# Will this change to a Trainium2 kernel pass its check?

The kernel runs 3 model parts in a row (qformer, siglip, santa) on the 8 cores of one Trainium2 chip. It is written with Tile and Bass and kept as a source tree under src/, which a build step joins into one file. The check builds it, runs it in the instruction-level simulator with the race detector on, and compares the outputs with a reference. The source before the change passes.

## The change

~~~diff
--- a/src/common/consts.py
+++ b/src/common/consts.py
@@ -1,17 +1,20 @@
+from concourse import mybir
 import ml_dtypes
 import numpy as np
 from src.common.arena import BF, F32
 class Consts:
     def __init__(self, k, put):
-        self.id32, self.ident = put("id32", [128, 128], F32), put("ident", [128, 128], BF)
-        self.ones = put("ones", [128, 128], BF)
+        self.ones, self.ident = put("ones", [128, 128], BF), put("ident", [128, 128], BF)
         self.epses = put("epses", [128, 2], F32)
-    def tables(self, nc):
+    def identity(self, k, s, ones):
+        s.pool.wait(ones)
+        how = dict(pattern=[[1, 128]], base=0, channel_multiplier=-1, compare_op=mybir.AluOpType.is_equal, fill=0.0)
+        s.pool.did(k.nc.gpsimd.affine_select(out=self.ident[:], in_=self.ones[:], **how))
+    def masks(self, nc):
         rows = np.zeros((8, 128), np.float32)
         rows[0::2, :64] = 1.0
         rows[1::2, 64:] = 1.0
-        half = nc.inline_tensor(rows.astype(ml_dtypes.bfloat16), name="half")
-        return nc.inline_tensor(np.eye(128, dtype=np.float32), name="eye"), half
+        return nc.inline_tensor(rows.astype(ml_dtypes.bfloat16), name="half")
     def fill(self, k, s):
         nc, pool = k.nc, s.pool
         for view, value in ((self.epses[:, 0:1], 1e-5), (self.epses[:, 1:2], 1e-6)):
--- a/src/common/setup.py
+++ b/src/common/setup.py
@@ -3,21 +3,15 @@
 from src.qformer import load as qformer_load
 def setup(k, p):
     nc, c, act, sp, take = k.nc, k.consts, k.nc.scalar, k.nc.sync, k.stream.take
-    eye, half = c.tables(nc)
+    half = c.masks(nc)
     with Section(k, "tokens") as s:
-        sem = take()
-        act.dma_start(out=c.id32[:], in_=eye[:, :]).then_inc(sem, 16)
-        s.counted(sem, 16, c.id32)
-        a = s.dve.did(nc.vector.memset(c.ones[:], 1.0))
-        b = s.dve.did(nc.vector.memset(k.warm.source[:], 1.0))
-        s.hand(c.ones, a)
-        s.hand(k.warm.source, b)
-        nc.vector.wait_ge(sem, 16)
-        s.dve.did(nc.vector.tensor_copy(c.ident[:], c.id32[:]))
-        for t, queue, (view, source) in zip(p.x_nat, (act, act, sp), qformer_load.tokens(k, p)):
+        for t, (view, source) in zip(p.x_nat, qformer_load.tokens(k, p)):
             sem = take()
-            queue.dma_start(out=view, in_=source).then_inc(sem, 16)
+            act.dma_start(out=view, in_=source).then_inc(sem, 16)
             s.counted(sem, 16, t)
+        ones = s.dve.did(nc.vector.memset(c.ones[:], 1.0))
+        s.dve.did(nc.vector.memset(k.warm.source[:], 1.0))
+        c.identity(k, s, ones)
     k.act_pid = act.partition_id()
     for t, view, source in qformer_load.value_weights(k, p):
         k.stream.load(t, (view, source), queue=act)
--- a/src/qformer/load.py
+++ b/src/qformer/load.py
@@ -33,7 +33,7 @@
     return [(p.w_v, p.w_v[:], blocks(k, "w_v")[:, :, own]), (p.row_v, p.row_v[:], k.ins["qformer_b_v"][own].unsqueeze(0))]
 def first(k, p, st):
     x = k.ins["qformer_x"]
-    src = k.ins["qformer_mem"].rearrange("(t p) f -> p t f", p=128)
+    src = k.ins["qformer_mem"].rearrange("(p t) f -> p t f", t=4)
     for t, cols in zip(p.mem_nat, (slice(0, 768), slice(768, 1408))):
         st.load(t, (t[:], src[:, :, cols]))
     st.load(p.x_own, (p.x_own[0:12, :], x[bass.ds(k.pid * 12, 12), :]), (p.x_own[12:32, :], x[bass.ds(k.pid * 20 + 96, 20), :]))
--- a/src/qformer/self_attention.py
+++ b/src/qformer/self_attention.py
@@ -12,8 +12,7 @@
     vps = a.bank(6)[:, 0:256].rearrange("p (t c) -> p t c", c=128)
     m = pe.did(chain(nc, kps, [(p.w_k[:, j, :], p.xT[:, j, :]) for j in range(6)]))
     n = pe.did(chain(nc, qps, [(p.w_q[:, j, :], p.xT[:, j, :]) for j in range(6)]))
-    turned = k.stack.turn(k, s, 6)
-    s.hand(6, turned)
+    turned = k.stack.turn(k, s, 7)
     for line in (act, s.dve, s.pool):
         line.wait(turned)
     act.wait(m)
@@ -28,13 +27,15 @@
         if t:
             act.wait(m)
             made.append(act.did(nc.scalar.copy(p.v_self[:], vps)))
+            s.hand(6, made[0])
     return keys, units, values, made
 def run(k, s, p, work, beside):
     keys, units, values, made = work
+    values(0)
     units = [(p.qz[:, u, :], p.kT_self[:], [keys, *units[u]]) for u in range(3)]
     groups = heads.whole(lambda t: p.v_self[:, t, :])
     nothing = lambda s: None
-    fill = [nothing, lambda s: values(0), lambda s: values(1), nothing, beside]
+    fill = [nothing, lambda s: values(1), nothing, nothing, beside]
     a = attend(k, s, units, 2, (groups, made), SCALE, SELF, k.attn.views(3, 2), heads.finish(k, s, p), fill)
     s.hand(p.mix_give, a)
 
--- a/src/schedule.py
+++ b/src/schedule.py
@@ -66,30 +66,30 @@
         k.x = Exchanges(k, names, [*p.shared(), *s.shared(), *t.shared(), k.y0_all, k.y1_all])
         setup(k, p)
         qformer_load.first(k, p, st)
+        qformer_load.later_vectors(k, k.stack3)
+        more_vectors(k, "vectors3", k.nc.sync, k.stack3)
+        extra = [*siglip_load.vectors(k, k.stack4), *santa_load.vectors(k, t, k.stack4)]
+        more_vectors(k, "vectors4", k.nc.sync, k.stack4, extra)
         qformer.self_half(k, p)
         st.after(p.mix_got[0])
         qformer_load.cross(k, p, st)
-        qformer_load.later_vectors(k, k.stack3)
-        more_vectors(k, "vectors3", k.nc.sync, k.stack3)
         qformer.first_out(k, p)
         qformer.cross_queries(k, p)
         st.after(p.x[0].all[-1])
         qformer_load.late(k, p, st)
         qformer_load.ffn_weights(k, p, st)
+        santa_load.loads(k, t, st, ("w_k",))
+        siglip_load.out_rest(k, st)
         qformer.cross_half(k, p)
-        extra = [*siglip_load.vectors(k, k.stack4), *santa_load.vectors(k, t, k.stack4)]
-        more_vectors(k, "vectors4", k.nc.sync, k.stack4, extra)
-        siglip_load.out_rest(k, st)
-        santa_load.loads(k, t, st, ("w_k",))
         qformer.second_out(k, p)
         st.after(p.x[1].all[-1])
         siglip_load.loads(k, s, st)
-        siglip_load.up_rest(k, s, st)
         qformer.ffn(k, p)
         pack(k, s)
         st.after(p.y.got[1])
         siglip_load.out_weights(k, s, st, slice(0, 4))
         siglip_load.down_rest(k, s, st)
+        siglip_load.up_rest(k, s, st)
         between(k, p, s)
         st.after(s.x[0].all[1])
         siglip_load.out_weights(k, s, st, slice(4, 8))
@@ -98,12 +98,12 @@
         natural(k, "y0_rows", p.y0T, p.y0, 6, (3,))
         st.after(s.mix_got)
         siglip_load.down_weights(k, s, st)
-        santa_load.loads(k, t, st, ("w_v",))
         siglip.out(k, s)
         st.after(s.x[1].all[1])
         santa_load.cache(k, "k_past", t.k_nat, st)
         for i in range(2):
             santa_load.half(k, st, "w_q", t.w_q, i)
+        santa_load.loads(k, t, st, ("w_v",))
         send(k, "y0", k.y0_all, p.y0, behind=s.x[1].all[1])
         siglip.ffn(k, s)
         santa.turn_keys(k, t)
~~~

## Review

The diff moves the value projections of self attention, turns k.stack on bank 7 instead of 6, and drops the hand of bank 6 after the turn. This look reads that whole file to see which engine waits stand around banks 6 and 7 and how the five fill entries line up. Which tiles and banks do these steps touch, and in what order?

~~~text
$ cat -n src/qformer/self_attention.py | sed -n '1,60p'
1	from concourse import mybir
2	from src.common.attend import attend
3	from src.common.matmul import chain
4	from src.qformer import heads
5	from src.qformer.config import SCALE
6	from src.qformer.plan import SELF
7	ALU = mybir.AluOpType
8	ACT = mybir.ActivationFunctionType
9	def project(k, s, p):
10	    nc, a, pe, act, ones = k.nc, k.arena, s.pe, s.act, k.consts.ones
11	    kps, qps = a.bank(3)[:, 0:256], a.bank(4)[:, 0:256]
12	    vps = a.bank(6)[:, 0:256].rearrange("p (t c) -> p t c", c=128)
13	    m = pe.did(chain(nc, kps, [(p.w_k[:, j, :], p.xT[:, j, :]) for j in range(6)]))
14	    n = pe.did(chain(nc, qps, [(p.w_q[:, j, :], p.xT[:, j, :]) for j in range(6)]))
15	    turned = k.stack.turn(k, s, 6)
16	    s.hand(6, turned)
17	    for line in (act, s.dve, s.pool):
18	        line.wait(turned)
19	    act.wait(m)
20	    keys = act.did(nc.scalar.activation(p.kT_self[:], kps, ACT.Identity, bias=k.col("q_b_k")))
21	    act.wait(heads.mask_bias(k, s, p, k.col("q_b_q"), 0))
22	    m = n
23	    units = heads.queries(k, s, p, qps, m, lambda lo, hi: k.col("q_b_q", parts=hi - lo, start=lo), 0)
24	    made = []
25	    def values(t):
26	        chain(nc, vps[:, t, :], [(p.xT[:, j, 128 * t : 128 * t + 128], p.w_v[:, j, :]) for j in range(6)], stop=False)
27	        m = pe.did(nc.tensor.matmul(vps[:, t, :], lhsT=ones[0:1, :], rhs=p.row_v[:], start=False, stop=True))
28	        if t:
29	            act.wait(m)
30	            made.append(act.did(nc.scalar.copy(p.v_self[:], vps)))
31	    return keys, units, values, made
32	def run(k, s, p, work, beside):
33	    keys, units, values, made = work
34	    units = [(p.qz[:, u, :], p.kT_self[:], [keys, *units[u]]) for u in range(3)]
35	    groups = heads.whole(lambda t: p.v_self[:, t, :])
36	    nothing = lambda s: None
37	    fill = [nothing, lambda s: values(0), lambda s: values(1), nothing, beside]
38	    a = attend(k, s, units, 2, (groups, made), SCALE, SELF, k.attn.views(3, 2), heads.finish(k, s, p), fill)
39	    s.hand(p.mix_give, a)
~~~

Self attention put the value projections and k.stack.turn in bank 6, with an act wait before the copy to p.v_self; those lines do not show what turn writes in its bank. The import on line 2 points to src/common/attend.py. Which fill slots are called where, which banks does attend use, and when are made and the p.v_self groups read?

~~~text
$ cat -n src/common/attend.py | sed -n '1,80p'
1	from concourse import mybir
2	from src.common.arena import BF, F32
3	from src.common.matmul import chain
4	from src.common.warm import BANK
5	ALU = mybir.AluOpType
6	ACT = mybir.ActivationFunctionType
7	class Rings:
8	    def __init__(self, rows, shifted, sums, outputs):
9	        self.rows, self.shifted, self.sums, self.outputs = rows, shifted, sums, outputs
10	    def banks(self):
11	        return [*self.rows, *self.shifted, *self.sums, *self.outputs]
12	def attend(k, s, units, tiles, values, scale, rings, scratch, finish, fill=()):
13	    nc, ones, ident = k.nc, k.consts.ones, k.consts.ident
14	    pe, act, dve = s.pe, s.act, s.dve
15	    diag, pT, maxes, recip = scratch
16	    pieces = -(-tiles // 4)
17	    each = tiles // pieces
18	    groups, value_marks = values
19	    fill, read, turned, exped, freed, summed = list(fill), [], [], [], [], []
20	    def maxima(u):
21	        q, keys, ready = units[u]
22	        pe.wait(*ready)
23	        for c in range(pieces):
24	            i = u * pieces + c
25	            if i >= len(rings.rows):
26	                pe.wait(read[i - len(rings.rows)])
27	            ps = k.arena.bank(rings.rows[i % len(rings.rows)])[:, 0 : 128 * each]
28	            a = pe.did(nc.tensor.matmul(ps, lhsT=q, rhs=keys[:, 128 * each * c : 128 * each * (c + 1)], start=True, stop=True))
29	            dve.wait(a)
30	            read.append(dve.did(nc.vector.tensor_reduce(maxes[:, 2 * u + c : 2 * u + c + 1], ps, mybir.AxisListType.X, ALU.max)))
31	        top, a = maxes[:, 2 * u : 2 * u + 1], read[-1]
32	        if pieces == 2:
33	            dve.wait(a)
34	            a = dve.did(nc.vector.tensor_tensor(top, top, maxes[:, 2 * u + 1 : 2 * u + 2], ALU.max))
35	        dve.wait(a)
36	        turned.append(dve.did(nc.vector.tensor_scalar(diag[:, u, :], ident[:], top, -1.0, ALU.mult, ALU.mult)))
37	    def weights(u):
38	        q, keys, _ = units[u]
39	        pe.wait(turned[u])
40	        for c in range(pieces):
41	            i = u * pieces + c
42	            if i >= len(rings.shifted):
43	                pe.wait(exped[i - len(rings.shifted)])
44	            ps = k.arena.bank(rings.shifted[i % len(rings.shifted)])[:, 0 : 128 * each]
45	            shift = diag[:, u, :].unsqueeze(1).broadcast_to([128, each, 128])
46	            nc.tensor.matmul(ps, lhsT=ones[:], rhs=shift, start=True, stop=False)
47	            for t in range(each):
48	                at = 128 * (each * c + t)
49	                ins = nc.tensor.matmul(ps[:, 128 * t : 128 * t + 128], lhsT=keys[:, at : at + 128], rhs=q, start=False, stop=t == each - 1)
50	            a = pe.did(ins)
51	            act.wait(a)
52	            exped.append(act.did(nc.scalar.activation(pT[:, u, each * c : each * (c + 1), :], ps, ACT.Exp, scale=scale)))
53	    def weigh(u):
54	        if u >= len(rings.sums):
55	            pe.wait(summed[u - len(rings.sums)])
56	        if u >= len(rings.outputs):
57	            pe.wait(freed[u - len(rings.outputs)])
58	        total = k.arena.bank(rings.sums[u % len(rings.sums)])[:, 0:128]
59	        for c in range(pieces):
60	            pe.wait(exped[u * pieces + c])
61	            pairs = [(ones[:], pT[:, u, t, :]) for t in range(each * c, each * (c + 1))]
62	            ins = chain(nc, total, pairs, start=c == 0, stop=c == pieces - 1)
63	        a = pe.did(ins)
64	        r = recip[:, 128 * (u % 4) : 128 * (u % 4) + 128]
65	        act.wait(a)
66	        a = act.did(nc.scalar.activation(r, total, ACT.Ln))
67	        summed.append(a)
68	        act.wait(a)
69	        inverse = act.did(nc.scalar.activation(r, r, ACT.Exp, scale=-1.0))
70	        pe.wait(*value_marks)
71	        o = k.arena.bank(rings.outputs[u % len(rings.outputs)])
72	        for rows, cols, value in groups(u):
73	            ins = chain(nc, o[rows, cols], [(value(t), pT[:, u, t, :]) for t in range(tiles)])
74	        a = pe.did(ins)
75	        freed.append(finish(u, o, r, (inverse, a)))
76	    n, lead = len(units), 1 if len(rings.rows) == 2 else 2
77	    for step in range(n + lead + 1):
78	        if step < n:
79	            maxima(step)
80	        if fill:
~~~

Attend reads p.v_self only after pe.wait on value_marks at line 70, which is the made list, and lines 76 to 80 begin a step loop whose fill call was cut off. Line 4 imports BANK from src.common.warm. This search is for the bank lists, the ring constants and the remaining turn calls. Which numbers are SELF and BANK, and who else uses banks 6 and 7?

~~~text
$ grep -rnE 'BANK\b|Rings\(|SELF\b|\.turn\(|\bbank\(|hand\([67]|fill\.pop|fill\[' src
src/common/turn.py:5:    ps = k.arena.bank(bank, BF)[:, 0 : n * rows].rearrange("p (j r) -> p j r", r=rows)
src/common/turn.py:12:    ps = k.arena.bank(bank, BF)[0:cols, 0 : 128 * n]
src/common/norm.py:23:    mean, var = (k.arena.bank(b)[:, 0:width] for b in (bank, bank + 1))
src/common/norm.py:32:        fill.pop(0)(s)
src/common/norm.py:45:        fill.pop(0)(s)
src/common/norm.py:55:        fill.pop(0)(s)
src/common/norm.py:60:        fill.pop(0)(s)
src/common/halves.py:31:        ps = k.arena.bank(bank)[:, 0 : 32 * self.cuts[-1]]
src/common/warm.py:1:BANK = 7
src/common/warm.py:7:        k.nc.tensor.matmul(k.arena.bank(BANK), lhsT=k.consts.ones[:], rhs=k.warm.source[:], start=True, stop=True)
src/common/arena.py:28:    def bank(self, i, dtype=F32):
src/common/vectors.py:23:        ps = k.arena.bank(bank, BF)[:, 0 : self.rows]
src/common/ffn.py:7:    ps = [k.arena.bank(banks[m])[0:n, 0:256] for m, n in enumerate(blocks)]
src/common/ffn.py:27:        ps = k.arena.bank(banks[turn])[:, 0 : 256 * n]
src/common/out_proj.py:5:    ps = k.arena.bank(bank)[:, 0 : nb * 32].rearrange("p (j t) -> p j t", t=32)
src/common/attend.py:4:from src.common.warm import BANK
src/common/attend.py:27:            ps = k.arena.bank(rings.rows[i % len(rings.rows)])[:, 0 : 128 * each]
src/common/attend.py:44:            ps = k.arena.bank(rings.shifted[i % len(rings.shifted)])[:, 0 : 128 * each]
src/common/attend.py:58:        total = k.arena.bank(rings.sums[u % len(rings.sums)])[:, 0:128]
src/common/attend.py:71:        o = k.arena.bank(rings.outputs[u % len(rings.outputs)])
src/common/attend.py:81:            fill.pop(0)(s)
src/common/attend.py:89:            if bank != BANK:
src/common/carry.py:9:        ps = k.arena.bank(bank)
src/qformer/self_attention.py:6:from src.qformer.plan import SELF
src/qformer/self_attention.py:11:    kps, qps = a.bank(3)[:, 0:256], a.bank(4)[:, 0:256]
src/qformer/self_attention.py:12:    vps = a.bank(6)[:, 0:256].rearrange("p (t c) -> p t c", c=128)
src/qformer/self_attention.py:15:    turned = k.stack.turn(k, s, 6)
src/qformer/self_attention.py:16:    s.hand(6, turned)
src/qformer/self_attention.py:38:    a = attend(k, s, units, 2, (groups, made), SCALE, SELF, k.attn.views(3, 2), heads.finish(k, s, p), fill)
src/qformer/layer.py:15:        self_attention.run(k, s, p, work, lambda s: memory.turn(k, s, p, range(0, 1)))
src/qformer/layer.py:19:        turned = memory.turn(k, s, p, range(1, 6))
src/qformer/layer.py:20:        inputs.turn_own(k, s, p, 3, k.stack2.turn(k, s, 4))
src/qformer/layer.py:40:        k.stack3.turn(k, s, 0)
src/qformer/layer.py:64:        k.stack4.turn(k, s, 5)
src/qformer/plan.py:5:SELF = Rings(rows=(0, 1), shifted=(2, 3), sums=(5,), outputs=(4,))
src/qformer/plan.py:6:CROSS = Rings(rows=(0, 1), shifted=(2, 3), sums=(5,), outputs=(4, 6))
src/qformer/memory.py:28:        ins = k.nc.tensor.matmul(k.arena.bank(KEYS[h]), lhsT=p.w_ck[:, j, 64 * h : 64 * h + 128], rhs=p.memT[:, j, :], start=j == 0, stop=j == 10)
src/qformer/memory.py:31:    ps, bias, give = k.arena.bank(KEYS[h]), k.col(f"q_b_ck{h}"), p.k_give[h]
src/qformer/memory.py:44:        ps = k.arena.bank(bank)[:, 0:384].rearrange("p (t c) -> p t c", c=192)
src/qformer/cross_attention.py:12:    ps = k.arena.bank(3)[:, 0:256]
(54 lines in all)
~~~

SELF uses rows 0 and 1, shifted 2 and 3, sums 5 and outputs 4, and warm.py line 1 sets BANK to 7, the bank that the change gives to k.stack.turn. The list named vectors.py line 23 for a bank view of BF and rows. This look reads vectors.py. What does turn write in its bank, which wait precedes it, and how does the stack get its semaphores and rows?

~~~text
$ cat -n src/common/vectors.py | sed -n '1,60p'
1	from src.common.arena import BF, F32
2	class Stack:
3	    def __init__(self, put, name, rows, dtype=BF):
4	        self.rows, self.used, self.at, self.parts = rows, 0, {}, []
5	        self.raw = put(name + "_raw", [rows, 128], dtype)
6	        self.cols, self.cols16 = put(name + "_cols", [128, rows], F32), put(name + "_cols16", [128, rows], BF)
7	    def add(self, name, src, rows, width=128, start=0, spread=None):
8	        if name not in self.at:
9	            n = 4 if spread else rows
10	            self.at[name] = (self.used, n)
11	            self.used += n
12	        first, step = spread or (0, 1)
13	        r0 = self.at[name][0] + first
14	        assert self.used <= self.rows, name
15	        out = self.raw[r0 : r0 + step * (rows - 1) + 1 : step, start : start + width]
16	        self.parts.append((out, src.rearrange("(r w) -> r w", w=width)))
17	    def reserve(self, name, n):
18	        self.at[name] = (self.used, n)
19	        self.used += n
20	        assert self.used <= self.rows, name
21	        return self.raw[self.used - n : self.used, :]
22	    def turn(self, k, s, bank):
23	        ps = k.arena.bank(bank, BF)[:, 0 : self.rows]
24	        a = s.pe.did(k.nc.tensor.transpose(ps, self.raw[:], k.consts.ident[0 : self.rows, 0 : self.rows]))
25	        s.dve.wait(a)
26	        s.dve.did(k.nc.vector.tensor_copy(self.cols16[:], ps))
27	        return s.dve.did(k.nc.vector.tensor_copy(self.cols[:], ps))
28	class Columns:
29	    def __init__(self, *stacks):
30	        self.stacks = stacks
31	    def find(self, name):
32	        return next((st.cols, *st.at[name]) for st in self.stacks if name in st.at)
33	    def cols(self, name, at, n):
34	        cols, c, _ = self.find(name)
35	        return cols[:, c + at : c + at + n]
36	    def col16(self, name, i):
37	        return next(st.cols16[:, st.at[name][0] + i : st.at[name][0] + i + 1] for st in self.stacks if name in st.at)
38	    def col(self, name, i=0, parts=128, start=0):
39	        cols, c, _ = self.find(name)
40	        return cols[start : start + parts, c + i : c + i + 1]
41	    def wide(self, name, width, lo=0, hi=None):
42	        cols, c, rows = self.find(name)
43	        hi = rows if hi is None else hi
44	        return cols[:, c + lo : c + hi].unsqueeze(2).broadcast_to([128, hi - lo, width])
~~~

The same list pointed to layer.py lines 15 to 64 for the order of memory.turn, the later stacks and self_attention.run. This look reads that file from its start. Which sections open, what do they use before and after the turn of k.stack, and where do warm matmuls stand in relation to it?

~~~text
$ cat -n src/qformer/layer.py | sed -n '1,70p'
1	from concourse import mybir
2	from src.common.ffn import down, up
3	from src.common.lines import Section
4	from src.common.out_proj import project
5	from src.common.warm import warm
6	from src.qformer import cross_attention, inputs, memory, residual, self_attention
7	from src.qformer.config import FF_BLOCKS
8	ALU = mybir.AluOpType
9	def self_half(k, p):
10	    with Section(k, "q_in") as s:
11	        warm(k, 5)
12	        inputs.turn_x(k, s, p)
13	    with Section(k, "q_self") as s:
14	        work = self_attention.project(k, s, p)
15	        self_attention.run(k, s, p, work, lambda s: memory.turn(k, s, p, range(0, 1)))
16	    k.x.scatter("mix0", p.mix_got[0][:], p.mix_give[:])
17	def first_out(k, p):
18	    with Section(k, "q_keys") as s:
19	        turned = memory.turn(k, s, p, range(1, 6))
20	        inputs.turn_own(k, s, p, 3, k.stack2.turn(k, s, 4))
21	        memory.keys(k, s, p, 0, 6, turned)
22	        s.pe.wait(*turned.values())
23	    with Section(k, "q_out0") as s:
24	        ps, a = project(k, s, lambda c: p.w_o[:, c, :], lambda c: p.mix_got[0][:, c, :], 8, 6, 0)
25	        marks = []
26	        fill = [lambda s: memory.keys(k, s, p, 6, 9), lambda s: memory.keys(k, s, p, 9, 12)]
27	        fill += [lambda s: marks.append(memory.keys(k, s, p, 12, 22)), lambda s: memory.keys_out(k, s, p, 1, marks[0])]
28	        residual.close(k, s, p, ps, (a,), ("q_g_a", "q_b_a", None), fill)
29	        memory.keys_out(k, s, p, 0, marks[0])
30	    p.x[0].send(k)
31	    k.x.within_pair("k", p.kT, p.k_give)
32	def cross_queries(k, p):
33	    with Section(k, "q_cross_q") as s:
34	        memory.values(k, s, p, (0,))
35	        cross_attention.query_bias(k, s, p)
36	        memory.values(k, s, p, (1,))
37	        for give in p.v_give:
38	            s.hand(give, (s.act, s.act.n), (s.dve, s.dve.n))
39	        cross_attention.queries(k, s, p)
40	        k.stack3.turn(k, s, 0)
41	        warm(k, 6)
42	    k.x.within_pair("v", p.v, p.v_give)
43	def cross_half(k, p):
44	    with Section(k, "q_cross") as s:
45	        s.act.touch(k.attn.pT, k.attn.recip)
46	        s.dve.touch(k.attn.diag, k.attn.maxes, p.mix_give)
47	        cross_attention.run(k, s, p)
48	        warm(k, 7)
49	    k.x.scatter("mix1", p.mix_got[1][:], p.mix_give[:])
50	def second_out(k, p):
51	    with Section(k, "q_out1") as s:
52	        s.dve.wait(p.b_co.make(k, s, lambda c, j: p.w_co[:, c, 128 * j : 128 * j + 128], 8, "q_b_cv", [(0, 6, 128, "q_b_co", 0)], 3))
53	        s.dve.did(k.nc.vector.tensor_tensor(p.xb[:], p.xb[:], p.b_co.wide(6, 32), ALU.add))
54	        s.dve.settle()
55	        ps, a = project(k, s, lambda c: p.w_co[:, c, :], lambda c: p.mix_got[1][:, c, :], 8, 6, 0)
56	        residual.close(k, s, p, ps, (a,), ("q_g_c", "q_b_c", "q_b_down"), [lambda s: warm(k, 2), lambda s: warm(k, 3)])
57	        p.b_up.make(k, s, lambda j, m: p.w_up[:, j, 128 * m : 128 * m + 128], 6, "q_b_c", [(0, 3, 128, "q_b_up", 0)], 4)
58	        warm(k, 18)
59	        k.nc.scalar.preload_act_table_set("gelu_apprx_tanh_and_others")
60	    p.x[1].send(k)
61	def ffn(k, p):
62	    with Section(k, "q_ffn") as s:
63	        marks = up(k, s, p.w_up, p.x[1], FF_BLOCKS, p.b_up.col, p.hid, (0, 1, 2))
64	        k.stack4.turn(k, s, 5)
65	        down(k, s, p.w_down, p.hid, marks, p.y, 0, FF_BLOCKS, (3, 4))
66	    p.y.send(k, 0)
67	    with Section(k, "q_down") as s:
68	        down(k, s, p.w_down, p.hid, [], p.y, 1, FF_BLOCKS, (6,))
69	        k.nc.scalar.preload_act_table_set("natural_log_exp_and_others")
70	        warm(k, 16)
~~~

Line 25 of vectors.py makes DVE wait for the transpose at line 24, and layer.py lines 10 to 15 put warm(k, 5) in section q_in before q_self opens. Line 3 of layer.py imports Section from src.common.lines. Which waits does a Section place at its start and end, and what do hand, counted, did and touch do with tiles and banks?

~~~text
$ cat -n src/common/lines.py | sed -n '1,80p'
1	import re
2	class Line:
3	    def __init__(self, engine, sem):
4	        self.engine, self.sem, self.n = engine, sem, 0
5	    def did(self, ins):
6	        ins.then_inc(self.sem, 1)
7	        self.n += 1
8	        return self, self.n
9	    def wait(self, *marks):
10	        for line, n in marks:
11	            self.engine.wait_ge(line.sem, n)
12	    def touch(self, *places):
13	        for place in places:
14	            first = [slice(0, 1)] * (len(place.shape) - 1) + [slice(0, 2)]
15	            self.did(self.engine.memzero(place[tuple(first)]))
16	        self.settle()
17	    def settle(self):
18	        if self.n:
19	            self.engine.wait_ge(self.sem, self.n)
20	class Section:
21	    def __init__(self, k, name):
22	        self.k, self.name, self.done, self.handed = k, name, {}, set()
23	        nc = k.nc
24	        engines = {"pe": nc.tensor, "act": nc.scalar, "dve": nc.vector, "pool": nc.gpsimd}
25	        self.pe, self.act, self.dve, self.pool = (Line(e, k.sems[n]) for n, e in engines.items())
26	        self.lines = self.pe, self.act, self.dve, self.pool
27	    def hand(self, tensor, *marks):
28	        tensor = self.k.arena.psum[tensor] if isinstance(tensor, int) else tensor
29	        for line, n in marks:
30	            self.done.setdefault((line.sem, n), []).append(tensor[:])
31	        self.handed.add(tensor.name)
32	    def counted(self, sem, total, *tensors):
33	        self.done[(sem, total)] = [t[:] for t in tensors]
34	        self.handed.update(t.name for t in tensors)
35	    def __enter__(self):
36	        self.guard = self.k.tc.tile_critical(name=self.name, done=self.done)
37	        self.guard.__enter__()
38	        return self
39	    def __exit__(self, kind, value, trace):
40	        if kind is None:
41	            tensors = self.k.arena.tensors
42	            for line in self.lines:
43	                if not line.n:
44	                    continue
45	                body = " ".join(str(i) for i in self.k.nc.cur_bb.bb.instructions if str(i.engine) == str(line.engine.engine))
46	                named = dict.fromkeys(re.findall(r"sym_ap\(([^)]*)\)", body))
47	                rest = [tensors[n][:] for n in named if n in tensors and n not in self.handed]
48	                self.done.setdefault((line.sem, line.n), []).extend(rest)
49	        return self.guard.__exit__(kind, value, trace)
~~~

Lines.py showed that an engine's final count is attached to the tiles its instructions name that were not handed, so after the change c.ones and c.ident get final counts in section tokens; it did not show the entry waits. The diff also moves loads in schedule.py. How are the stacks, the stream and the plans placed there, and what do more_vectors and the st.after calls wait for?

~~~text
$ cat -n src/schedule.py | sed -n '30,109p'
30	        self.siglip_out = a.region("siglip_out", 20736)
31	        self.work = a.region("work", 62 * 1024)
32	        self.last = self.work.again(36 * 1024)
33	class State:
34	    def __init__(self, tc, ins, outs):
35	        self.tc, self.nc, self.ins, self.outs = tc, tc.nc, ins, outs
36	        self.arena = Arena(self.nc)
37	        self.memory = m = Memory(self.arena)
38	        put = m.kept.put
39	        self.sems = {n: tc.alloc_semaphore("line_" + n) for n in ("pe", "act", "dve", "pool")}
40	        self.consts, self.norm, self.attn = Consts(self, put), Norm(put), Scratch(put)
41	        self.stack, self.stack2, self.stack3, self.stack4 = (Stack(put, f"stack{i}", n) for i, n in enumerate((3, 21, 47, 100)))
42	        columns = Columns(self.stack, self.stack2, self.stack3, self.stack4)
43	        self.col, self.wide, self.cols, self.col16 = columns.col, columns.wide, columns.cols, columns.col16
44	        self.stream, self.warm = Stream(self), Warm(put, BF)
45	        self.y0_all = self.nc.dram_tensor("y0_all", [256, 768], BF)
46	        self.y1_all = self.nc.dram_tensor("y1_all", [256, 1152], BF)
47	        self.v_rows = self.nc.dram_tensor("v_rows", [12, 128], BF)
48	        self.w_rest = self.nc.dram_tensor("w_rest", [128, 1152], BF)
49	def between(k, p, s):
50	    with Section(k, "q_end") as sec:
51	        a = qformer.close(k, sec, p)
52	        siglip_residual.enter(k, sec, s, p.y0T, a)
53	    s.x[0].send(k)
54	def last(k, s, t):
55	    with Section(k, "s_end") as sec:
56	        santa_residual.enter(k, sec, t, s.y1T, siglip.close(k, sec, s))
57	    t.h.send(k)
58	    k.x.scatter("t_res", t.res_got[:], t.res_give[:].rearrange("p (s f) -> p s f", s=8))
59	def run(tc, ins, outs):
60	    k = State(tc, ins, outs)
61	    m, st = k.memory, k.stream
62	    p, s, t = QformerPlan(m), SiglipPlan(m), SantaPlan(m)
63	    with tc.manual_schedule():
64	        halves = [*p.x, p.y, *s.x, s.y, t.h]
65	        names = ["k", "v", "mix0", "mix1", "y0", "s_mix", "y1", "t_res", "t_q", "t_mix", "t_y", *[n for h in halves for n in h.names()]]
66	        k.x = Exchanges(k, names, [*p.shared(), *s.shared(), *t.shared(), k.y0_all, k.y1_all])
67	        setup(k, p)
68	        qformer_load.first(k, p, st)
69	        qformer.self_half(k, p)
70	        st.after(p.mix_got[0])
71	        qformer_load.cross(k, p, st)
72	        qformer_load.later_vectors(k, k.stack3)
73	        more_vectors(k, "vectors3", k.nc.sync, k.stack3)
74	        qformer.first_out(k, p)
75	        qformer.cross_queries(k, p)
76	        st.after(p.x[0].all[-1])
77	        qformer_load.late(k, p, st)
78	        qformer_load.ffn_weights(k, p, st)
79	        qformer.cross_half(k, p)
80	        extra = [*siglip_load.vectors(k, k.stack4), *santa_load.vectors(k, t, k.stack4)]
81	        more_vectors(k, "vectors4", k.nc.sync, k.stack4, extra)
82	        siglip_load.out_rest(k, st)
83	        santa_load.loads(k, t, st, ("w_k",))
84	        qformer.second_out(k, p)
85	        st.after(p.x[1].all[-1])
86	        siglip_load.loads(k, s, st)
87	        siglip_load.up_rest(k, s, st)
88	        qformer.ffn(k, p)
89	        pack(k, s)
90	        st.after(p.y.got[1])
91	        siglip_load.out_weights(k, s, st, slice(0, 4))
92	        siglip_load.down_rest(k, s, st)
93	        between(k, p, s)
94	        st.after(s.x[0].all[1])
95	        siglip_load.out_weights(k, s, st, slice(4, 8))
96	        siglip_load.up_weights(k, s, st)
97	        siglip.attention(k, s)
98	        natural(k, "y0_rows", p.y0T, p.y0, 6, (3,))
99	        st.after(s.mix_got)
100	        siglip_load.down_weights(k, s, st)
101	        santa_load.loads(k, t, st, ("w_v",))
102	        siglip.out(k, s)
103	        st.after(s.x[1].all[1])
104	        santa_load.cache(k, "k_past", t.k_nat, st)
105	        for i in range(2):
106	            santa_load.half(k, st, "w_q", t.w_q, i)
107	        send(k, "y0", k.y0_all, p.y0, behind=s.x[1].all[1])
108	        siglip.ffn(k, s)
109	        santa.turn_keys(k, t)
~~~

Schedule.py lines 40 to 41 put consts and stacks in kept memory; lines 87 to 92 showed that pack(k, s) stands after up_rest and before down_rest, and line 48 names a DRAM w_rest. Those lines did not show what more_vectors waits for. What do pack and up_rest read and write, where do santa w_k and w_v lie, and who else uses id32 or mem?

~~~text
$ grep -rnE 'w_rest|_rest\b|def pack|id32|w_k\b.*put|w_v\b.*put|stack4|v_rows|up_nat|\"mem|mem_nat|def more_vectors|\.region\(|\.again\(|identity|warm\(k' src
src/schedule.py:26:        self.kept = a.region("kept", 25 * 1024)
src/schedule.py:27:        self.early = a.region("early", 43520)
src/schedule.py:28:        self.outs = a.region("outs", 24576)
src/schedule.py:29:        self.siglip = a.region("siglip", 29120)
src/schedule.py:30:        self.siglip_out = a.region("siglip_out", 20736)
src/schedule.py:31:        self.work = a.region("work", 62 * 1024)
src/schedule.py:32:        self.last = self.work.again(36 * 1024)
src/schedule.py:41:        self.stack, self.stack2, self.stack3, self.stack4 = (Stack(put, f"stack{i}", n) for i, n in enumerate((3, 21, 47, 100)))
src/schedule.py:42:        columns = Columns(self.stack, self.stack2, self.stack3, self.stack4)
src/schedule.py:47:        self.v_rows = self.nc.dram_tensor("v_rows", [12, 128], BF)
src/schedule.py:48:        self.w_rest = self.nc.dram_tensor("w_rest", [128, 1152], BF)
src/schedule.py:80:        extra = [*siglip_load.vectors(k, k.stack4), *santa_load.vectors(k, t, k.stack4)]
src/schedule.py:81:        more_vectors(k, "vectors4", k.nc.sync, k.stack4, extra)
src/schedule.py:82:        siglip_load.out_rest(k, st)
src/schedule.py:87:        siglip_load.up_rest(k, s, st)
src/schedule.py:92:        siglip_load.down_rest(k, s, st)
src/common/warm.py:5:def warm(k, n):
src/common/setup.py:9:        act.dma_start(out=c.id32[:], in_=eye[:, :]).then_inc(sem, 16)
src/common/setup.py:10:        s.counted(sem, 16, c.id32)
src/common/setup.py:16:        s.dve.did(nc.vector.tensor_copy(c.ident[:], c.id32[:]))
src/common/setup.py:38:        for stack in (k.stack3, k.stack4):
src/common/setup.py:43:def more_vectors(k, name, queue, stack, extra=()):
src/common/consts.py:6:        self.id32, self.ident = put("id32", [128, 128], F32), put("ident", [128, 128], BF)
src/qformer/layer.py:11:        warm(k, 5)
src/qformer/layer.py:41:        warm(k, 6)
src/qformer/layer.py:48:        warm(k, 7)
src/qformer/layer.py:56:        residual.close(k, s, p, ps, (a,), ("q_g_c", "q_b_c", "q_b_down"), [lambda s: warm(k, 2), lambda s: warm(k, 3)])
src/qformer/layer.py:58:        warm(k, 18)
src/qformer/layer.py:64:        k.stack4.turn(k, s, 5)
src/qformer/layer.py:70:        warm(k, 16)
src/qformer/layer.py:75:    fill = [lambda s: warm(k, 2), lambda s: warm(k, 3), lambda s: warm(k, 4)]
src/qformer/plan.py:16:        self.mem_nat = [p("mem_nat0", [128, 4, 768], BF), p("mem_nat1", [128, 4, 640], BF)]
src/qformer/plan.py:18:        self.memT = p("memT", [128, 11, 512], BF)
src/qformer/memory.py:11:        nat, first = (p.mem_nat[0], 0) if hi <= 6 else (p.mem_nat[1], 6)
src/qformer/load.py:37:    for t, cols in zip(p.mem_nat, (slice(0, 768), slice(768, 1408))):
src/santa/layer.py:13:    k.stream.load(k.v_rows, (k.v_rows[:, :], p.v_new[:]), reads=[p.v_new])
src/santa/layer.py:14:    row = k.v_rows[:, :].unsqueeze(0)
src/santa/layer.py:15:    k.stream.load(p.v_nat, (p.v_nat[80:81, :, 3, :], row), reads=[k.v_rows])
src/santa/layer.py:27:        warm(k, 14)
src/santa/layer.py:38:        warm(k, 6)
(70 lines in all)
~~~

The search put id32 in consts.py and setup.py, but its list stopped at 40 of 70 lines; the printed lines hold a call of up_rest, but no definition of pack or up_rest and not the place of the santa weights. It showed setup.py line 38 looping over stack3 and stack4 and more_vectors at line 43. What does that loop write, and which semaphore, section and queue does more_vectors use when it now runs before self_half?

~~~text
$ cat -n src/common/setup.py | sed -n '1,70p'
1	from src.common.lines import Section
2	from src.qformer import heads
3	from src.qformer import load as qformer_load
4	def setup(k, p):
5	    nc, c, act, sp, take = k.nc, k.consts, k.nc.scalar, k.nc.sync, k.stream.take
6	    eye, half = c.tables(nc)
7	    with Section(k, "tokens") as s:
8	        sem = take()
9	        act.dma_start(out=c.id32[:], in_=eye[:, :]).then_inc(sem, 16)
10	        s.counted(sem, 16, c.id32)
11	        a = s.dve.did(nc.vector.memset(c.ones[:], 1.0))
12	        b = s.dve.did(nc.vector.memset(k.warm.source[:], 1.0))
13	        s.hand(c.ones, a)
14	        s.hand(k.warm.source, b)
15	        nc.vector.wait_ge(sem, 16)
16	        s.dve.did(nc.vector.tensor_copy(c.ident[:], c.id32[:]))
17	        for t, queue, (view, source) in zip(p.x_nat, (act, act, sp), qformer_load.tokens(k, p)):
18	            sem = take()
19	            queue.dma_start(out=view, in_=source).then_inc(sem, 16)
20	            s.counted(sem, 16, t)
21	    k.act_pid = act.partition_id()
22	    for t, view, source in qformer_load.value_weights(k, p):
23	        k.stream.load(t, (view, source), queue=act)
24	    with Section(k, "setup") as s:
25	        k.pid = sp.partition_id()
26	        for i, (t, view, source) in enumerate(qformer_load.own_weights(k, p)):
27	            sem = take()
28	            sp.dma_start(out=view, in_=source).then_inc(sem, 16)
29	            s.counted(sem, 16, t)
30	            if i == 1:
31	                sem = take()
32	                for view, source in qformer_load.own_vectors(k, p, k.stack, half):
33	                    sp.dma_start(out=view, in_=source).then_inc(sem, 16)
34	                s.counted(sem, 16 * len(k.stack.parts), k.stack.raw)
35	        act.preload_act_table_set("natural_log_exp_and_others")
36	        c.fill(k, s)
37	        heads.zeros(k, s, p)
38	        for stack in (k.stack3, k.stack4):
39	            s.pool.settle()
40	            s.pool.did(nc.gpsimd.memset(stack.raw[:], 0.0))
41	    qformer_load.norm_vectors(k, k.stack2)
42	    more_vectors(k, "vectors2", act, k.stack2)
43	def more_vectors(k, name, queue, stack, extra=()):
44	    parts, sem = [*stack.parts, *[x for _, *xs in extra for x in xs]], k.stream.take()
45	    with Section(k, name) as s:
46	        for view, source in parts:
47	            queue.dma_start(out=view, in_=source).then_inc(sem, 16)
48	        s.counted(sem, 16 * len(parts), stack.raw, *[t for t, *_ in extra])
~~~

The limited list of the earlier search left pack, up_rest and the santa weights open. This narrower search covers those names, the code that takes stream semaphores and the tiles that the changed loads fill. Where are the rest weights placed and read, where do santa w_k and w_v lie, and what stands between a load and its tile's earlier readers?

~~~text
$ grep -rnE 'k\.w_rest|def (up_rest|down_rest|out_rest|pack|take|after|loads?|half)\b|"(up_rest|w_up_rest|t_w_k|t_w_v|santa_w_k|w_k|w_v|k_nat|v_nat|w_q)"|w_up1|rest\b.*(p|put)\(|self\.w_(k|v|up|rest)\b' src
src/schedule.py:48:        self.w_rest = self.nc.dram_tensor("w_rest", [128, 1152], BF)
src/schedule.py:83:        santa_load.loads(k, t, st, ("w_k",))
src/schedule.py:101:        santa_load.loads(k, t, st, ("w_v",))
src/schedule.py:106:            santa_load.half(k, st, "w_q", t.w_q, i)
src/common/stream.py:11:    def take(self):
src/common/stream.py:14:    def load(self, tensor, *parts, reads=(), run=RUN, queue=None):
src/common/stream.py:24:    def after(self, buffer):
src/qformer/plan.py:13:        self.w_q, self.w_k, self.w_v, self.w_cq = (p(n, [128, 6, 128], BF) for n in ("w_q", "w_k", "w_v", "w_cq"))
src/qformer/plan.py:25:        self.w_up = p("w_up", [128, 6, 384], BF)
src/qformer/load.py:30:    return [(t, t[:], blocks(k, n)[:, :, own]) for n, t in (("w_k", p.w_k), ("w_q", p.w_q))]
src/qformer/load.py:33:    return [(p.w_v, p.w_v[:], blocks(k, "w_v")[:, :, own]), (p.row_v, p.row_v[:], k.ins["qformer_b_v"][own].unsqueeze(0))]
src/santa/plan.py:8:        self.w_k, self.w_v = p("t_w_k", [128, 16, 128], BF), p("t_w_v", [128, 16, 128], BF)
src/santa/plan.py:9:        self.w_q, self.w_o = ([p(f"t_{n}{i}", [128, 8, 256], BF) for i in range(2)] for n in ("w_q", "w_o"))
src/santa/load.py:6:def loads(k, p, st, names, queue=None):
src/santa/load.py:10:def half(k, st, name, pair, i, queue=None):
src/build.py:158:def load(name):
src/siglip/pack.py:2:def pack(k, p):
src/siglip/plan.py:11:        self.w_up = p("s_w_up", [128, 9, 512], BF)
src/siglip/plan.py:15:        self.up_rest, self.down_rest = p("s_up_rest", [128, 9, 208], BF), p("s_down_rest", [104, 2, 1152], BF)
src/siglip/plan.py:31:        self.hid, self.hid_rest = p("s_hid", [128, 4, 256], BF), p("s_hid_rest", [104, 2, 32], BF)
src/siglip/load.py:5:def loads(k, p, st):
src/siglip/load.py:6:    for t, name in zip(p.w_raw, ("w_q", "w_k", "w_v")):
src/siglip/load.py:10:def up_rest(k, p, st):
src/siglip/load.py:12:def down_rest(k, p, st):
src/siglip/load.py:17:def out_rest(k, st):
src/siglip/load.py:19:    out = k.w_rest.rearrange("(h r e) c -> h r e c", h=2, r=8)
src/siglip/load.py:20:    st.load(k.w_rest, *[(out[h], src[h, :, 64:72, :]) for h in range(2)], run=1152)
src/siglip/load.py:25:    rest = [(t[:, 4, :], k.w_rest[:, :])] if cores.stop == 8 else []
src/siglip/load.py:26:    st.load(t, *parts, *rest, reads=[k.w_rest] if rest else ())
~~~

The setup lines showed that the stack3 and stack4 memsets precede both new more_vectors places, and that stack.raw and extra tiles share one counted semaphore; they did not show the tiles in extra. The last search put t_w_k and t_w_v at src/santa/plan.py line 8. In which regions do those weights and the other santa tiles lie?

~~~text
$ cat -n src/santa/plan.py | sed -n '1,50p'
1	from src.common.arena import BF
2	from src.common.carry import Carried
3	from src.common.halves import Gathered
4	CUTS = (0, 8, 16)
5	class Plan:
6	    def __init__(self, m):
7	        p = m.early.again().put
8	        self.w_k, self.w_v = p("t_w_k", [128, 16, 128], BF), p("t_w_v", [128, 16, 128], BF)
9	        self.w_q, self.w_o = ([p(f"t_{n}{i}", [128, 8, 256], BF) for i in range(2)] for n in ("w_q", "w_o"))
10	        p = m.kept.put
11	        self.rows = p("t_rows", [1, 128 + 256], BF)
12	        p = m.outs.again().put
13	        self.k_nat, self.v_nat = p("t_k_nat", [80, 12, 4, 128], BF), p("t_v_nat", [81, 12, 4, 128], BF)
14	        p = m.last.put
15	        self.kT = p("t_kT", [128, 12 * 321 + 48], BF)
16	        self.res_give, self.res_got = p("t_res_give", [128, 16 * 12], BF), p("t_res_got", [128, 8, 24], BF)
17	        self.h = Gathered(p, "t_h", CUTS, 12)
18	        self.q_give, self.q_got = p("t_q_give", [128, 8, 24], BF), p("t_q_got", [128, 16, 24], BF)
19	        self.b_q, self.h_own = Carried(p, "c_t_q", 2), p("t_h_own", [128, 16, 12], BF)
20	        self.v_new = p("t_v_new", [12, 128], BF)
21	        self.pT = p("t_pT", [81, 4, 192], BF)
22	        self.diag = p("t_diag", [128, 3, 64], BF)
23	        self.mix_give, self.mix_all = p("t_mix_give", [128, 192], BF), p("t_mix_all", [128, 11, 192], BF)
24	        self.y, self.y_all = p("t_y", [96, 256], BF), p("t_y_all", [96, 8, 256], BF)
25	    def shared(self):
26	        return [self.res_got, *self.h.all, self.q_got, self.mix_all, self.y_all]
~~~

Santa's plan puts t_w_k first in the re-used early region, 4096 bytes of it (16*128 elements of 2 bytes), and t_rows in kept. The change loads t_w_k before cross_half. Which qformer tiles share those bytes of early, how does the stream take semaphores, and does siglip code read up_rest before its new load?

~~~text
$ grep -rnE 'p\(f?"([a-ru-z]|t[^_]|s[^_])|p\(n, \[|^        p = m\.|p\.up_rest|alloc_semaphore|sems\[|self\.(free|pool|sem|taken|count|ring|busy)\b.*=|return .*sem|BANKS|clear' src
src/schedule.py:39:        self.sems = {n: tc.alloc_semaphore("line_" + n) for n in ("pe", "act", "dve", "pool")}
src/common/lines.py:4:        self.engine, self.sem, self.n = engine, sem, 0
src/common/lines.py:25:        self.pe, self.act, self.dve, self.pool = (Line(e, k.sems[n]) for n, e in engines.items())
src/common/stream.py:10:        self.ring = [k.tc.alloc_semaphore(f"ring{i}") for i in range(SLOTS)]
src/common/exchange.py:10:        self.sem = dict(zip(names, self.c.sems))
src/common/exchange.py:13:        self.c.wait_inc(self.sem[name], inc, acquire=[got])
src/common/exchange.py:15:        inc = self.c.remote_dma_broadcast_einops(got[:, 0:8, :], given[:], remote_sem=self.sem[name], rearrange="R p S f -> S p R f")
src/common/exchange.py:18:            inc += self.c.remote_dma_broadcast_einops(out, src, remote_sem=self.sem[name], rearrange="R p S f -> S (R p) f")
src/common/exchange.py:19:        self.c.wait_inc(self.sem[name], inc, acquire=[got[:]])
src/common/exchange.py:34:                self.c.wait_inc(self.sem[name], len(pairs) * (4 * 16 + 4 * 8), acquire=[got])
src/common/exchange.py:41:        self.c.wait_inc(self.sem[name], 2 * 16, acquire=[got[:]])
src/qformer/plan.py:12:        p = m.early.put
src/qformer/plan.py:13:        self.w_q, self.w_k, self.w_v, self.w_cq = (p(n, [128, 6, 128], BF) for n in ("w_q", "w_k", "w_v", "w_cq"))
src/qformer/plan.py:14:        self.x_nat = [p("x_nat0", [96, 768], BF), p("x_nat1", [80, 768], BF), p("x_nat2", [80, 768], BF)]
src/qformer/plan.py:15:        self.x_own = p("x_own", [32, 768], BF)
src/qformer/plan.py:16:        self.mem_nat = [p("mem_nat0", [128, 4, 768], BF), p("mem_nat1", [128, 4, 640], BF)]
src/qformer/plan.py:17:        self.w_ck, self.w_cv = (p(n, [128, 11, 192], BF) for n in ("w_ck", "w_cv"))
src/qformer/plan.py:18:        self.memT = p("memT", [128, 11, 512], BF)
src/qformer/plan.py:19:        p = m.outs.put
src/qformer/plan.py:20:        self.w_o, self.w_co = (p(n, [128, 8, 768], BF) for n in ("w_o", "w_co"))
src/qformer/plan.py:21:        p = m.kept.put
src/qformer/plan.py:22:        self.y0T = p("y0T", [128, 6, 32], BF)
src/qformer/plan.py:23:        self.y0 = p("y0", [32, 768], BF)
src/qformer/plan.py:24:        p = m.work.put
src/qformer/plan.py:25:        self.w_up = p("w_up", [128, 6, 384], BF)
src/qformer/plan.py:26:        self.w_down = p("w_down", [128, 3, 768], BF)
src/qformer/plan.py:27:        self.xT = p("xT", [128, 6, 256], BF)
src/qformer/plan.py:28:        self.row_v = p("q_row_v", [1, 128], BF)
src/qformer/plan.py:29:        self.masked_bias = p("masked_bias", [128, 2], F32)
src/qformer/plan.py:31:        self.qz = p("qz", [128, 3, 128], BF)
src/qformer/plan.py:32:        self.kT = p("kT", [128, 2, 512], BF)
src/qformer/plan.py:33:        self.v = p("v", [128, 2, 4 * 128], BF)
src/qformer/plan.py:34:        self.kT_self = p("kT_self", [128, 256], BF)
src/qformer/plan.py:35:        self.v_self = p("v_self", [128, 2, 128], BF)
src/qformer/plan.py:37:        self.mix_give = p("mix_give", [128, 8, 32], BF)
src/qformer/plan.py:38:        self.mix_got = [p(f"mix_got{n}", [128, 8, 32], BF) for n in (0, 1)]
src/qformer/plan.py:39:        self.xb = p("xb", [128, 6, 32], F32)
src/qformer/plan.py:40:        self.r = p("r", [128, 6, 32], F32)
src/qformer/plan.py:43:        self.hid = p("hid", [128, 3, 256], BF)
src/santa/plan.py:7:        p = m.early.again().put
(51 lines in all)
~~~

The search showed early holding w_q, w_k and w_v, 1536 bytes each (6*128*2), in order, so t_w_k's 4096 bytes meet these three if the re-used region starts at the same base, as is likely. It did not show how take() picks from the ring in stream.py line 10 or who reads up_rest; its 40-line limit cut the list. What does the check report on the changed kernel?

## Verdict

1. The change builds ident on Pool, turns k.stack in bank 7, runs values(0) and values(1) earlier, permutes memory tokens and moves loads.
2. Ident: DVE copied id32 behind a DMA wait; now Pool waits for the ones memset, and lines.py 42-48 give unhanded tiles final counts. The select's semantics were not read; likely an identity.
3. Bank 7: warm writes it on PE in q_in, ahead of the transpose on PE. DVE waits for the transpose (vectors.py 25). Act waits for turned before keys, and maxima waits for keys (attend.py 22), so later PE writes to bank 7 follow the DVE copies.
4. Bank 6: values(1) is called in fill step 1. Weigh waits for made (attend.py 70); its call step was not read, likely step 2. The hand now names the act copy.
5. t_w_k likely covers w_q, w_k and w_v in early. Projections use them in q_self, before the new load; Tile likely orders it.
6. vectors3 and vectors4 follow the stack memsets in setup. t_rows lies in kept; whether siglip adds extra tiles was not read and stays open.
7. Memory tokens are permuted in mem_nat; keys and values both likely come from memT, so the sums agree.
8. Open: semaphore reuse in the ring, and whether pack reads up_rest, now loaded after it. The ring weighs most; a section likely orders reuse. The outcome is likely a pass.

Forecast: passes.

## The check

~~~text
tile_stack_qformer_siglip_santa.py: 45 modules, 1585 lines
Relative error of output 0 in the simulator: 3.470e-03
Relative error of output 1 in the simulator: 4.524e-03
Relative error of output 2 in the simulator: 5.281e-03
1 passed
~~~

## What the pass rests on

The check passed with relative errors from 3.470e-03 to 5.281e-03; that output did not show the ring's rule or the readers of up_rest. The hunk moved values(0) ahead of attend, hence ahead of the waits in maxima, and moved the turn to bank 7. What do the changed lines now put on PE between the transpose and values(0)?

~~~text
$ cat -n src/qformer/self_attention.py | sed -n '9,42p'
9	def project(k, s, p):
10	    nc, a, pe, act, ones = k.nc, k.arena, s.pe, s.act, k.consts.ones
11	    kps, qps = a.bank(3)[:, 0:256], a.bank(4)[:, 0:256]
12	    vps = a.bank(6)[:, 0:256].rearrange("p (t c) -> p t c", c=128)
13	    m = pe.did(chain(nc, kps, [(p.w_k[:, j, :], p.xT[:, j, :]) for j in range(6)]))
14	    n = pe.did(chain(nc, qps, [(p.w_q[:, j, :], p.xT[:, j, :]) for j in range(6)]))
15	    turned = k.stack.turn(k, s, 7)
16	    for line in (act, s.dve, s.pool):
17	        line.wait(turned)
18	    act.wait(m)
19	    keys = act.did(nc.scalar.activation(p.kT_self[:], kps, ACT.Identity, bias=k.col("q_b_k")))
20	    act.wait(heads.mask_bias(k, s, p, k.col("q_b_q"), 0))
21	    m = n
22	    units = heads.queries(k, s, p, qps, m, lambda lo, hi: k.col("q_b_q", parts=hi - lo, start=lo), 0)
23	    made = []
24	    def values(t):
25	        chain(nc, vps[:, t, :], [(p.xT[:, j, 128 * t : 128 * t + 128], p.w_v[:, j, :]) for j in range(6)], stop=False)
26	        m = pe.did(nc.tensor.matmul(vps[:, t, :], lhsT=ones[0:1, :], rhs=p.row_v[:], start=False, stop=True))
27	        if t:
28	            act.wait(m)
29	            made.append(act.did(nc.scalar.copy(p.v_self[:], vps)))
30	            s.hand(6, made[0])
31	    return keys, units, values, made
32	def run(k, s, p, work, beside):
33	    keys, units, values, made = work
34	    values(0)
35	    units = [(p.qz[:, u, :], p.kT_self[:], [keys, *units[u]]) for u in range(3)]
36	    groups = heads.whole(lambda t: p.v_self[:, t, :])
37	    nothing = lambda s: None
38	    fill = [nothing, lambda s: values(1), nothing, nothing, beside]
39	    a = attend(k, s, units, 2, (groups, made), SCALE, SELF, k.attn.views(3, 2), heads.finish(k, s, p), fill)
40	    s.hand(p.mix_give, a)
~~~

Lines 15 to 34 place k.stack.turn, heads.mask_bias, heads.queries and then values(0), with no PE wait written in that file between them. Whether heads issues any PE work or wait there was not shown. Lines 20 and 22 lead to heads.py. Does any line in heads.py name PE or touch a bank?

~~~text
$ grep -rnE 'pe\b|bank|tensor\.|def |\.wait\(' src/qformer/heads.py
2:ALU = mybir.AluOpType
3:ACT = mybir.ActivationFunctionType
4:def queries(k, s, p, ps, ready, bias, which):
7:    dve.wait(ready)
9:    act.wait(ready)
15:def zeros(k, s, p):
19:def mask_bias(k, s, p, bias, which):
22:def whole(value):
24:def finish(k, s, p):
27:    def run(u, o, r, marks):
28:        dve.wait(*marks)
~~~

The heads.py search covers the PE work between the turn and values(0); the bank views remain to be settled, since line 12 of self_attention.py takes bank 6 as F32 and vectors.py line 23 takes its bank as BF. Earlier search results put bank() at arena.py line 28. Do both views name one PSUM tensor and the same bytes?

~~~text
$ cat -n src/common/arena.py | sed -n '1,45p'
1	from concourse import mybir
2	BF = mybir.dt.bfloat16
3	F32 = mybir.dt.float32
4	SIZE = {BF: 2, F32: 4}
5	SLAB = 206 * 1024
6	class Arena:
7	    def __init__(self, nc):
8	        self.nc = nc
9	        self.base = (nc.sbuf_base + 31) // 32 * 32
10	        self.slab = nc.alloc_sbuf_tensor("slab", [128, SLAB], mybir.dt.uint8)
11	        self.top = 0
12	        self.psum = [nc.alloc_psum_tensor(f"bank{i}", [128, 512], F32) for i in range(8)]
13	        self.tensors = {t.name: t for t in self.psum}
14	    def at(self, name, shape, dtype, offset):
15	        n = SIZE[dtype]
16	        for s in shape[1:]:
17	            n *= s
18	        end = offset + (n + 31) // 32 * 32
19	        assert end <= SLAB, f"{name} ends at {end}, past the slab"
20	        t = self.nc.alloc_sbuf_tensor_at(name, list(shape), dtype, offset=self.base + offset)
21	        self.tensors[t.name] = t
22	        return t, end
23	    def region(self, name, size):
24	        r = Region(self, name, self.top, size)
25	        self.top += size
26	        assert self.top <= SLAB, f"{name} ends at {self.top}"
27	        return r
28	    def bank(self, i, dtype=F32):
29	        ap = self.psum[i][:]
30	        return ap if dtype == F32 else ap.bitcast(dtype)
31	class Region:
32	    def __init__(self, arena, name, start, size):
33	        self.arena, self.name, self.start, self.size, self.top = arena, name, start, size, start
34	    def put(self, name, shape, dtype):
35	        t, self.top = self.arena.at(name, shape, dtype, self.top)
36	        assert self.top <= self.start + self.size, f"{name} ends at {self.top - self.start} of {self.size} in {self.name}"
37	        return t
38	    def again(self, offset=0):
39	        return Region(self.arena, self.name, self.start + offset, self.size - offset)
~~~

Heads.py showed no PE or bank line among its matches, and arena.py line 30 bitcasts the one tensor of a bank, so BF and F32 views of bank 6 share bytes. Whether the race detector follows PSUM accesses as it does SBUF was not shown. Which lines of the library tie RaceCondition to PSUM?

~~~text
$ grep -rnE 'RaceCondition|race_detect.*(psum|PSUM)|(psum|PSUM).*race' lib/concourse
(library or docs, not printed)
~~~

The search pointed to race_detector.pyi lines 41 to 54, which define a RaceCondition and a subclass PsumBankConflict at line 44. The stub should tell which of the two a PE write over a bank that DVE still reads would raise. Under what accesses does PsumBankConflict arise?

~~~text
$ cat -n lib/concourse/race_detector.pyi | sed -n '36,60p'
(library or docs, not printed)
~~~

The stub showed that PsumBankConflict covers two engines in one bank and quadrant with nothing ordering them, whatever the bytes. Bank 6 would receive values(0) from PE right after the transpose while DVE copies the turned columns, and only the choice of bank 7 keeps them apart. With the turn put back in bank 6, does the check report an unordered PE write?

The turn of k.stack in bank 7 keeps its DVE copies (vectors.py 26-27) apart from values(0), which PE now issues at line 34 of self_attention.py, ahead of the wait for keys in attend.py line 22. Before the change, values(0) came after that wait, and keys followed turned. With the turn in bank 6, PE writes the value projection over the bank from which DVE still copies the columns, and no wait orders the two. The run should stop on a race report.

~~~diff
--- a/src/qformer/self_attention.py
+++ b/src/qformer/self_attention.py
@@ -12,7 +12,7 @@
     vps = a.bank(6)[:, 0:256].rearrange("p (t c) -> p t c", c=128)
     m = pe.did(chain(nc, kps, [(p.w_k[:, j, :], p.xT[:, j, :]) for j in range(6)]))
     n = pe.did(chain(nc, qps, [(p.w_q[:, j, :], p.xT[:, j, :]) for j in range(6)]))
-    turned = k.stack.turn(k, s, 7)
+    turned = k.stack.turn(k, s, 6)
     for line in (act, s.dve, s.pool):
         line.wait(turned)
     act.wait(m)
~~~

The build passes, and the run stops with a data race, likely PsumBankConflict, on bank 6 between the PE matmul of values(0) and a DVE tensor_copy of Stack.turn.

~~~text
tile_stack_qformer_siglip_santa.py: 45 modules, 1585 lines
E   concourse.bass_interp.WorkerRaceCondition: Worker process crashed during simulation: 1 (exit code 1), 2 (exit code 1), 3 (exit code 1), 4 (exit code 1), 5 (exit code 1), 6 (exit code 1), 7 (exit code 1), 8 (exit code 1)
E   Worker 1 raised bass_rust.PsumBankConflict: PSUM bank conflict (core 0): DVE READ(bank6) and the earlier PE WRITE(bank6) both use PSUM bank 6, partitions 0-31, and nothing orders them: the earlier instruction is PE instruction #39 and engine DVE is only synchronized with PE instructions through #36. Two engines may not access one 2048-byte PSUM bank within the same 32-partition quadrant at the same time, reads included and whether or not their bytes overlap (here partitions 0-127 on PE and 0-127 on DVE): the bank is one single-ported RAM per partition and the hardware does not arbitrate. On trn2 the NEFF runs to completion and NRT reports TRAINIUM_NC_ERROR_TYPE_PSUM_COLLISION (NRT_EXEC_COMPLETED_WITH_ERR, code 1004), a colliding read can return corrupted data and a colliding Activation or DVE write is mostly dropped; measured for every pairing of a PE write, an Activation read or write and a DVE read or write in one block, clean across quadrants and across banks. Order the two with a semaphore wait, or put them on different banks. (neuron-cc's scheduler fences such pairs, in a pa
E   Prior Instruction I-410 :  PE Matmult out=[dt.float32@bank6_set:[[512, 128], [1, 128]]] in=[dt.bfloat16@timed_kernel/w_v_121_set+256:[[768, 128], [1, 128]], dt.bfloat16@timed_kernel/xT_138_set+512:[[1536, 128], [1, 128]]] start_tensor_calc=False stop_tensor_calc=False tile_size=(128, 128) tile_position=(0, 0)  layer=timed_kernel
E   Current Instruction I-393 : DVE TensorCopy wait:S[line_dve]>=5 out=[dt.bfloat16@timed_kernel/stack0_cols16_108_set:[[3, 128], [1, 3]]] in=[dt.bfloat16@bank6_set:[[1024, 128], [1, 3]]]  update:S[line_dve]++1 layer=timed_kernel
E   Prior WRITE AP: PhysicalAccessPattern(ap=[[512, 128], [1, 128]], offset=0, dtype=dt.float32, dynamic_ap_info=None, memref='bank6', memsetref='bank6_set', shape_register=None, bass_ap=None)
E   Current READ AP: PhysicalAccessPattern(ap=[[1024, 128], [1, 3]], offset=0, dtype=dt.bfloat16, dynamic_ap_info=None, memref='bank6', memsetref='bank6_set', shape_register=None, bass_ap=None)
E   Prior Instruction Traceback:
E     File "test_sim_stack_qformer_siglip_santa.py", line 1161, in test_tile_stack_qformer_siglip_santa
E       _rtest()
E     File "test_sim_stack_qformer_siglip_santa.py", line 867, in test_tile_stack_qformer_siglip_santa
E       _ret = tile_stack_qformer_siglip_santa_kernel(tc, ins, outs)
E     File "src/main.py:14, in tile_stack_qformer_siglip_santa_kernel
E       schedule__run(tc, ins, outs)
E     File "src/schedule.py:73, in schedule__run
E       qformer_layer__self_half(k, p)
E     File "src/qformer/layer.py:15, in qformer_layer__self_half
E       qformer_self_attention__run(k, s, p, work, lambda s: qformer_memory__turn(k, s, p, range(0, 1)))
E     File "src/qformer/self_attention.py:34, in qformer_self_attention__run
E       values(0)
E     File "src/qformer/self_attention.py:25, in values
E       common_matmul__chain(nc, vps[:, t, :], [(p.xT[:, j, 128 * t : 128 * t + 128], p.w_v[:, j, :]) for j in range(6)], stop=False)
E     File "src/common/matmul.py:4, in common_matmul__chain
E       ins = nc.tensor.matmul(out, lhsT=lhsT, rhs=rhs, start=start and i == 0, stop=stop and i == last)
E   Current Instruction Traceback:
E     File "test_sim_stack_qformer_siglip_santa.py", line 1161, in test_tile_stack_qformer_siglip_santa
E       _rtest()
E     File "test_sim_stack_qformer_siglip_santa.py", line 867, in test_tile_stack_qformer_siglip_santa
E       _ret = tile_stack_qformer_siglip_santa_kernel(tc, ins, outs)
E     File "src/main.py:14, in tile_stack_qformer_siglip_santa_kernel
E       schedule__run(tc, ins, outs)
E     File "src/schedule.py:73, in schedule__run
E       qformer_layer__self_half(k, p)
E     File "src/qformer/layer.py:14, in qformer_layer__self_half
E       work = qformer_self_attention__project(k, s, p)
E     File "src/qformer/self_attention.py:15, in qformer_self_attention__project
E       turned = k.stack.turn(k, s, 6)
E     File "src/common/vectors.py:26, in turn
E       s.dve.did(k.nc.vector.tensor_copy(self.cols16[:], ps))
E   (The other workers' errors are in this exception's `raised`, and on stderr.)
1 failed
~~~

## Why

In src/qformer/self_attention.py the change issues values(0) on PE at line 34, before maxima in src/common/attend.py (line 22) makes PE wait for keys, which ACT computes after waiting for turned. The DVE copies of Stack.turn (src/common/vectors.py, lines 26 and 27) read bank 7, while values(0) writes bank 6. With only the turn put back in bank 6, worker 1 raised PsumBankConflict between a PE matmul of values(0) and the DVE copy to stack0_cols16. The passing run does not isolate the Pool-built ident, the permuted memory tokens or the moved loads. In these versions, values(0) and the turn's copies held in one bank with values(0) behind the keys wait, and in two banks without it; in one bank without it they failed.

Read before the verdict: src/qformer/self_attention.py:1-60, src/common/attend.py:1-80, src/common/vectors.py:1-60, src/qformer/layer.py:1-70, src/common/lines.py:1-80, src/schedule.py:30-109, src/common/setup.py:1-70, src/santa/plan.py:1-50.
